# Will this change to a Trainium2 kernel pass its check?

The kernel runs 3 model parts in a row (llama1b, internvit, internlm) on the 8 cores of one Trainium2 chip. It is written with Tile and Bass and kept as a source tree under src/, which a build step joins into one file. The check builds it, runs it in the instruction-level simulator with the race detector on, and compares the outputs with a reference. The source before the change passes.

## The change

~~~diff
--- a/src/schedule.py
+++ b/src/schedule.py
@@ -17,8 +17,8 @@
          "T": attention.weights, "V": attention.values, "X": attention.mix_columns, "W": attention.output,
          "A": middle.residual, "E": middle.scale, "B": middle.spread}
 ATTEND1 = """
-    F0 Q0 F1 R0 F2 Q1 H0 F3 S0 R1 D0 Q2 H1 F4 R2 M0 S1 D1 Q3 H2 T0 M1 S2 V0 T1 Q4 R3 D2 H3 V1 M2 X0 S3 D3 T2 F5 V2 X1 R4 W0 X2 W1 W2 M3
-    Q5 H4 R5 T3 H5 S4 D4 A0 V3 M4 E0 S5 D5 T4 B0 X3 M5 V4 T5 W3 X4 V5 W4 X5 W5"""
+    F0 Q0 F1 R0 F2 Q1 H0 F3 S0 R1 Q2 D0 H1 R2 Q3 M0 H2 F4 R3 S1 T0 D1 Q4 H3 M1 S2 T1 D2 V0 R4 M2 V1 X0 S3 D3 T2 X1 W0 V2 W1 X2 M3 W2
+    H4 F5 S4 Q5 D4 R5 A0 T3 H5 M4 E0 S5 D5 T4 B0 V3 M5 V4 X3 T5 X4 W3 V5 W4 X5 W5"""
 LATE = {
     "L": tail.left, "a": tail.sum_left, "n": iv_front.norm, "p": iv_front.spread, "R": tail.right, "Y": tail.sum_right,
     "Q": iv_front.project, "v": iv_front.value_rows, "S": iv_attention.scores, "D": iv_attention.maxima, "M": iv_attention.max_rows,
@@ -81,7 +81,8 @@
             e.exchange.credit("hid free", [a.h4T[:], a.recv4[:]], [e.at["down"]])
             lm_mlp.clear(e)
 def llama_attention(e, pid):
-    e.stream.want(*plan.loads(e.ins), *iv_plan.loads(e.ins), *lm_plan.loads(e.ins))
+    loads = [*plan.loads(e.ins), *iv_plan.loads(e.ins), *lm_plan.loads(e.ins)]
+    e.stream.want(*loads[:13])
     consts.load_gains(e, ["llama1b_g_a"], e.nc.scalar)
     front.trig(e, 0)
     e.nc.scalar.preload_act_table_set("natural_log_exp_and_others")
@@ -95,6 +96,9 @@
         if step == "F1":
             consts.load_biases(e)
             consts.load_gains(e, [n for n in consts.GAINS if n != "llama1b_g_a"], e.nc.sync)
+        if step == "B0":
+            e.sp.wait(e.at["h0", "got"])
+            e.stream.want(*loads[13:])
         if step == "W0":
             middle.own(e, pid)
             consts.turn_biases(e)
~~~

## Review

The change reorders ATTEND1, splits the stream's want list at index 13, and adds a wait of e.sp on e.at["h0", "got"] at step B0. Which names do the step letters map to in src/schedule.py?

~~~text
$ cat -n src/schedule.py | sed -n '1,80p'
1	from src.common import consts
2	from src.common.env import Env
3	from src.common.names import BF
4	from src.common.sections import section
5	from src.common.rows import first_row
6	from src.internlm import front as lm_front
7	from src.internlm import mlp as lm_mlp
8	from src.internlm import plan as lm_plan
9	from src.internvit import attention as iv_attention
10	from src.internvit import front as iv_front
11	from src.internvit import middle as iv_middle
12	from src.internvit import mlp as iv_mlp
13	from src.internvit import plan as iv_plan
14	from src.internvit import tail as iv_tail
15	from src.llama import attention, front, middle, mlp, plan, tail
16	STEPS = {"F": front.turn, "Q": front.project, "R": front.rotary, "H": front.heads, "S": attention.scores, "D": attention.maxima, "M": attention.max_rows,
17	         "T": attention.weights, "V": attention.values, "X": attention.mix_columns, "W": attention.output,
18	         "A": middle.residual, "E": middle.scale, "B": middle.spread}
19	ATTEND1 = """
20	    F0 Q0 F1 R0 F2 Q1 H0 F3 S0 R1 D0 Q2 H1 F4 R2 M0 S1 D1 Q3 H2 T0 M1 S2 V0 T1 Q4 R3 D2 H3 V1 M2 X0 S3 D3 T2 F5 V2 X1 R4 W0 X2 W1 W2 M3
21	    Q5 H4 R5 T3 H5 S4 D4 A0 V3 M4 E0 S5 D5 T4 B0 X3 M5 V4 T5 W3 X4 V5 W4 X5 W5"""
22	LATE = {
23	    "L": tail.left, "a": tail.sum_left, "n": iv_front.norm, "p": iv_front.spread, "R": tail.right, "Y": tail.sum_right,
24	    "Q": iv_front.project, "v": iv_front.value_rows, "S": iv_attention.scores, "D": iv_attention.maxima, "M": iv_attention.max_rows,
25	    "T": iv_attention.weights, "V": iv_attention.values, "X": iv_attention.mix_columns, "W": iv_attention.output,
26	    "N": iv_middle.norm, "P": iv_middle.spread, "U": iv_mlp.up, "G": iv_mlp.down, "Z": iv_tail.run,
27	    "y": lm_front.norm, "z": lm_front.spread, "K": lm_mlp.up, "J": lm_mlp.down, "O": lm_mlp.rows_out,
28	}
29	HAND_OVER = "L1 L2 L3 L4 a0 n0 L5 R0 p0 R1 a1 n1 R2 p1 R3"
30	LAYER2 = """
31	    Q0 Q1 v0 S0 S1 D0 M0 D1 S2 T0 D2 M1 S3 T1 M2 D3 S4 D4 V0 M3 T2 V1 M4 T3 X0 X1 V2 W0 W1 X2 T4 V3 W2 V4 X3 X4 W3 W4 N0 R4 P0 N1 R5 P1
32	    U0 R6 G0 U1 Z0 Y2 Y3 Y0 y0 G1 z0 G2 Y1"""
33	LAYER3 = "G3 G4 K0 K1 Z1 Z2"
34	LAST = "J0 J1 O0 O1"
35	def run(tc, ins, outs):
36	    e = Env(tc, ins, outs)
37	    nc, a = tc.nc, e.arena
38	    pid = nc.sync.partition_id()
39	    y0, y1, y2 = (nc.dram_tensor(n, s, BF) for n, s in (("y0_all", [8, 112, 2048]), ("y1_all", [8, 112, 1024]), ("y2_all", [8, 16, 2048])))
40	    with section(e, "llama"):
41	        llama_attention(e, pid)
42	        llama_mlp(e)
43	        late(e, HAND_OVER)
44	    with section(e, "internvit"):
45	        late(e, LAYER2)
46	        e.exchange.to_rank0("y0", y0, a.y0[0:112, :], [y0, a.y0], [e.at["y0_all"]])
47	    store(e, pid, 0, y0)
48	    with section(e, "internlm"):
49	        late(e, LAYER3)
50	        e.exchange.to_rank0("y1", y1, a.y1[0:112, :], [y1, a.y1], [e.at["y1", i] for i in range(3)])
51	    store(e, pid, 1, y1)
52	    with section(e, "last"):
53	        late(e, LAST)
54	        e.exchange.to_rank0("y2", y2, a.y2[16:32, :], [y2, a.y2], [e.at["y2", side, q] for side in range(2) for q in range(2)])
55	    nc.sync.dma_start(out=outs[2][:, :].rearrange("(c i) n -> c i n", i=16), in_=y2[0:6], cond=pid < 1)
56	def late(e, order):
57	    a = e.arena
58	    table = e.nc.scalar.preload_act_table_set
59	    sends = {"L2": lambda: tail.send_left(e, 0), "L5": lambda: tail.send_left(e, 1), "R1": lambda: tail.send_right(e, 0, 2),
60	             "R3": lambda: tail.send_right(e, 2, 4), "W0": lambda: iv_attention.send(e, 0, 1), "W2": lambda: iv_attention.send(e, 1, 3),
61	             "G0": lambda: iv_mlp.send(e, 0, 1), "G2": lambda: iv_mlp.send(e, 1, 3), "G4": lambda: iv_mlp.send(e, 3, 5)}
62	    tables = {"N1": "gelu_apprx_tanh_and_others", "U1": "natural_log_exp_and_others", "y0": "silu_and_others"}
63	    for step in order.split():
64	        i = int(step[1])
65	        LATE[step[0]](e, i)
66	        if step in sends:
67	            sends[step]()
68	        if step in tables:
69	            table(tables[step])
70	        if step in ("R4", "R5", "R6"):
71	            tail.send_right(e, i, i + 1)
72	        if step == "L2":
73	            iv_front.ones(e)
74	        if step == "W4":
75	            iv_attention.send(e, 3, 5)
76	            e.stream.release("w2_qkvo", e.at["part2", 4, "pe"], e.at["qkv2", 1])
77	            e.exchange.credit("part2 free", [a.h3Tb[:]], [e.at[o, "sent"] for o in ("o20", "o21", "o23")])
78	        if step == "R6":
79	            for j in range(0, 8, 2):
80	                e.stream.release(("w_down", j), e.at["down"], e.at["h31", "got"])
~~~

These lines printed the letter table (F front.turn, W attention.output, A middle.residual, E middle.scale, B middle.spread) but not the changed function. What does llama_attention do at each step, and what do the lines after it do?

~~~text
$ cat -n src/schedule.py | sed -n '80,150p'
80	                e.stream.release(("w_down", j), e.at["down"], e.at["h31", "got"])
81	            e.exchange.credit("hid free", [a.h4T[:], a.recv4[:]], [e.at["down"]])
82	            lm_mlp.clear(e)
83	def llama_attention(e, pid):
84	    e.stream.want(*plan.loads(e.ins), *iv_plan.loads(e.ins), *lm_plan.loads(e.ins))
85	    consts.load_gains(e, ["llama1b_g_a"], e.nc.scalar)
86	    front.trig(e, 0)
87	    e.nc.scalar.preload_act_table_set("natural_log_exp_and_others")
88	    front.trig(e, 1)
89	    consts.fill(e)
90	    front.trig(e, 2)
91	    for step in ATTEND1.split():
92	        STEPS[step[0]](e, int(step[1]))
93	        if step in ("F0", "F1", "F2"):
94	            front.trig(e, 3 + int(step[1]))
95	        if step == "F1":
96	            consts.load_biases(e)
97	            consts.load_gains(e, [n for n in consts.GAINS if n != "llama1b_g_a"], e.nc.sync)
98	        if step == "W0":
99	            middle.own(e, pid)
100	            consts.turn_biases(e)
101	    through = [(lane.sem, lane.count) for lane in (e.pe, e.act, e.dve, e.pool)]
102	    e.stream.join(12, *through)
103	    e.stream.join(13, *through)
104	def llama_mlp(e):
105	    for j in range(8):
106	        mlp.hidden(e, 0, j)
107	        if j == 2:
108	            middle.residual(e, 1)
109	            middle.scale(e, 1)
110	        if j == 3:
111	            middle.spread(e, 1)
112	    for j in range(8):
113	        mlp.hidden(e, 1, j)
114	        if j == 0:
115	            tail.clear(e)
116	            iv_plan.fold(e, 0, [e.at["columns", 1]])
117	        if j == 4:
118	            iv_plan.fold(e, 1, [e.at["fold", 0]])
119	    e.at["hTB free"] = (e.pe.sem, e.pe.count)
120	    e.nc.scalar.preload_act_table_set("natural_log_exp_and_others")
121	def store(e, pid, i, y):
122	    for t in range(i, 6):
123	        r = first_row(t)
124	        dst = e.outs[i][128 * (t - i) : 128 * (t - i) + 128, :].rearrange("(c i) n -> c i n", i=16)
125	        e.nc.sync.dma_start(out=dst, in_=y[:, r : r + 16, :], cond=pid < 1)
~~~

The W0 step and the two joins at 102-103 were shown; the stream's definition was not among them. Where are the stream, exchange and lane classes, and the functions that set marks, in src/common?

~~~text
$ grep -rnE '^class |^    def |^def |"got"' src/common
src/common/norm.py:2:def inv_sqrt(e, out, x, scale, ready):
src/common/arena.py:80:class Arena:
src/common/arena.py:81:    def __init__(self, nc):
src/common/arena.py:86:    def __getattr__(self, name):
src/common/sections.py:4:def section(e, name):
src/common/banks.py:2:class Bank:
src/common/banks.py:3:    def __init__(self, ap):
src/common/banks.py:5:class Banks:
src/common/banks.py:6:    def __init__(self, nc):
src/common/banks.py:9:    def next(self, lane):
src/common/stream.py:1:class Stream:
src/common/stream.py:2:    def __init__(self, e, tensors, now):
src/common/stream.py:6:    def want(self, *loads):
src/common/stream.py:9:    def feed(self):
src/common/stream.py:22:    def tensor(self, key):
src/common/stream.py:25:    def release(self, key, *marks):
src/common/stream.py:28:    def join(self, slot, *marks):
src/common/lanes.py:1:class Lane:
src/common/lanes.py:2:    def __init__(self, tc, eng, name):
src/common/lanes.py:4:    def mark(self, ins):
src/common/lanes.py:8:    def settle(self):
src/common/lanes.py:10:    def wait(self, *marks):
src/common/lanes.py:15:class Gate:
src/common/lanes.py:16:    def __init__(self, tc, name, tensors):
src/common/lanes.py:18:    def raise_by(self, n):
src/common/rows.py:2:def first_row(t):
src/common/rows.py:4:def gather(e, bank, pieces, base=()):
src/common/rows.py:14:def columns(e, src, rows, blocks, ready, evacuate):
src/common/consts.py:8:def gain(e, name):
src/common/consts.py:11:def bias(e, name, rows=slice(0, 128)):
src/common/consts.py:14:def load_gains(e, names, queue):
src/common/consts.py:25:def load_biases(e):
src/common/consts.py:32:def turn_biases(e):
src/common/consts.py:38:def fill(e):
src/common/env.py:6:class Env:
src/common/env.py:7:    def __init__(self, tc, ins, outs):
src/common/env.py:18:    def gate(self, name, tensors):
src/common/exchange.py:4:class Exchange:
src/common/exchange.py:5:    def __init__(self, e):
src/common/exchange.py:7:    def send(self, name, out, src, tensors, after, repeat=None, rearrange=None, **sizes):
(44 lines in all)
~~~

Which load is the thirteenth entry of loads in src/llama/plan.py, and which come after it?

~~~text
$ cat -n src/llama/plan.py | sed -n '1,50p'
1	def view(slot, shape, at=0):
2	    n = 1
3	    for s in shape:
4	        n *= s
5	    names = "abcd"[: len(shape)]
6	    return slot[:, at : at + n].rearrange(f"p ({' '.join(names)}) -> p {' '.join(names)}", **dict(zip(names, shape)))
7	def features(w, k):
8	    return w.rearrange("(p k) n -> p k n", k=k)
9	def blocks(w):
10	    return w.rearrange("(k p) n -> p k n", p=128)
11	def x_tile(ins, t):
12	    return ("x", t), lambda s: [(s[:, 0:2048], ins["llama1b_x"][128 * t : 128 * t + 128, :])]
13	def loads(ins):
14	    w = lambda name: ins["llama1b_w_" + name]
15	    out = [
16	        x_tile(ins, 0),
17	        ("w_q", lambda s: [(view(s, [16, 256]), features(w("q")[:, :], 16))]),
18	        ("w_kv", lambda s: [(view(s, [16, 64], 1024 * i), features(w(c)[:, :], 16)) for i, c in enumerate("kv")]),
19	        *(x_tile(ins, t) for t in range(1, 6)),
20	        ("w_o", lambda s: [(view(s, [2, 2048]), blocks(w("o")[:, :]))]),
21	    ]
22	    for j in range(0, 8, 2):
23	        out += [(("w_" + c, j), lambda s, c=c, j=j: [(view(s, [16, 256]), features(w(c)[:, 128 * j : 128 * j + 256], 16))]) for c in ("gate", "up")]
24	    return out + [(("w_down", j), lambda s, j=j: [(view(s, [2, 2048]), blocks(w("down")[128 * j : 128 * j + 256, :]))]) for j in range(0, 8, 2)]
~~~

Counting lines 16 to 23 of src/llama/plan.py, the first thirteen loads are three, five x tiles, w_o, and w_gate and w_up for j 0 and 2; the fourteenth is w_gate for j 4. How does the stream assign slots, feed the list, and join marks to slots 12 and 13?

~~~text
$ cat -n src/common/stream.py | sed -n '1,50p'
1	class Stream:
2	    def __init__(self, e, tensors, now):
3	        self.e, self.tensors = e, tensors
4	        self.queue, self.free, self.slot_of, self.mark, self.n = [], [(s, ()) for s in range(now)], {}, {}, 0
5	        self.touched = set()
6	    def want(self, *loads):
7	        self.queue += loads
8	        self.feed()
9	    def feed(self):
10	        e = self.e
11	        while self.queue and self.free:
12	            key, parts = self.queue.pop(0)
13	            s, marks = self.free.pop(0)
14	            self.n += 1
15	            e.sp.wait(*marks)
16	            gate = e.gate(f"load{self.n}", [self.tensors[s]])
17	            for out, src in parts(self.tensors[s]):
18	                e.nc.sync.dma_start(out=out, in_=src).then_inc(gate.sem, 16)
19	                self.mark[key] = gate.raise_by(16)
20	            self.slot_of[key] = s
21	            self.touched.add(s)
22	    def tensor(self, key):
23	        self.touched.add(self.slot_of[key])
24	        return self.tensors[self.slot_of[key]]
25	    def release(self, key, *marks):
26	        self.free.append((self.slot_of[key], marks))
27	        self.feed()
28	    def join(self, slot, *marks):
29	        self.free.append((slot, marks))
30	        self.feed()
~~~

How do Lane.wait, mark and settle behave, and what does Gate.raise_by count, so that an extra wait on e.sp can be judged?

~~~text
$ cat -n src/common/lanes.py | sed -n '1,40p'
1	class Lane:
2	    def __init__(self, tc, eng, name):
3	        self.eng, self.name, self.sem, self.count, self.seen = eng, name, tc.alloc_semaphore(name), 0, {}
4	    def mark(self, ins):
5	        ins.then_inc(self.sem, 1)
6	        self.count += 1
7	        return self.sem, self.count
8	    def settle(self):
9	        self.wait((self.sem, self.count))
10	    def wait(self, *marks):
11	        for m in marks:
12	            if m is not None and self.seen.get(m[0].num, 0) < m[1]:
13	                self.eng.wait_ge(*m)
14	                self.seen[m[0].num] = m[1]
15	class Gate:
16	    def __init__(self, tc, name, tensors):
17	        self.sem, self.count, self.tensors = tc.alloc_semaphore(name), 0, tensors
18	    def raise_by(self, n):
19	        self.count += n
20	        return self.sem, self.count
~~~

How does the exchange set the got labels, and on which queue does a send run?

~~~text
$ cat -n src/common/exchange.py | sed -n '1,70p'
1	from concourse.replica_groups import get_cc_xor_peer_info
2	from src.common.names import ALL
3	ARRIVALS = 3 * 16 + 4 * 8
4	class Exchange:
5	    def __init__(self, e):
6	        self.e, self.first = e, True
7	    def send(self, name, out, src, tensors, after, repeat=None, rearrange=None, **sizes):
8	        e = self.e
9	        got, sent = e.gate("got_" + name, tensors[:1]), e.gate("sent_" + name, tensors[1:])
10	        e.pool.wait(*after)
11	        extra = dict(bir_kernel_barrier=ALL) if self.first else {}
12	        self.first = False
13	        kind = dict(repeat=repeat) if repeat else dict(rearrange=rearrange)
14	        e.nc.gpsimd.remote_dma_broadcast_einops(out, src, remote_sem=got.sem, local_sem=sent.sem, sizes=sizes or None, **kind, **extra)
15	        e.at[name, "got"] = got.raise_by(16)
16	        e.at[name, "sent"] = sent.raise_by(e.nc.gpsimd.remote_dma_broadcast_local_sem_inc)
17	    def credit(self, name, buffers, after):
18	        e = self.e
19	        gate, sent = e.gate("credit_" + name, []), e.gate("said_" + name, [])
20	        e.pool.wait(*after)
21	        word = e.nc.gpsimd.remote_sem_update_broadcast(gate.sem, sent.sem, replica_group_size=8, release=buffers)
22	        e.at[name] = gate.raise_by(word.ins.remote_sem_inc())
23	        e.at[name, "sent"] = sent.raise_by(word.ins.local_sem_inc())
24	    def to_rank0(self, name, out, src, tensors, after):
25	        e, g = self.e, self.e.nc.gpsimd
26	        got, sent = e.gate("got_" + name, tensors[:1]), e.gate("sent_" + name, tensors[1:])
27	        e.pool.wait(*after)
28	        for arm in g.switch_core_id(n=512):
29	            rank = arm.logical % 8
30	            if rank:
31	                to = get_cc_xor_peer_info(arm.logical, rank, node_id_4=arm.node_id_4)
32	                engines = bin(to.peer_dma_mask).count("1")
33	                assert engines == (16 if rank < 4 else 8)
34	                g.remote_dma(out[rank], src, got.sem, sent.sem, pid=to.peer_pid, routing_id=to.peer_routing_id, dma_engine_mask=to.peer_dma_mask)
35	                g.sem_inc(got.sem, ARRIVALS)
36	                if engines < 16:
37	                    g.sem_inc(sent.sem, 16 - engines)
38	            else:
39	                g.sem_inc(sent.sem, 16)
40	        e.at[name, "got"], e.at[name, "sent"] = got.raise_by(ARRIVALS), sent.raise_by(16)
41	        own = e.gate("own_" + name, tensors)
42	        e.act.wait(*after)
43	        e.nc.scalar.dma_start(out=out[0], in_=src).then_inc(own.sem, 16)
44	        e.at[name, "own"] = own.raise_by(16)
~~~

Step B0 calls middle.spread, and W0 calls middle.own. Where is the h0 message sent, what does it wait for, and which tiles does it write?

~~~text
$ cat -n src/llama/middle.py | sed -n '1,70p'
1	from src.common import rows
2	from src.common.consts import gain
3	from src.common.names import AF, AXIS, OP
4	from src.common.norm import inv_sqrt
5	from concourse import bass
6	def own(e, pid):
7	    nc, a = e.nc, e.arena
8	    gate = e.gate("own", [a.own])
9	    e.pool.wait(e.at["pick"], e.at["fills"])
10	    e.pool.settle()
11	    e.at["x1_zero"] = e.pool.mark(nc.gpsimd.memset(a.x1[32:64, :], 0.0))
12	    e.pool.wait(e.at["x1_zero"])
13	    e.sp.wait(e.at["fills"])
14	    for t in range(6):
15	        r = rows.first_row(t)
16	        nc.sync.dma_start(out=a.own[r : r + 16, :], in_=e.ins["llama1b_x"][bass.ds(pid * 16 + 128 * t, 16), :]).then_inc(gate.sem, 16)
17	        e.at["own"] = gate.raise_by(16)
18	def residual(e, half):
19	    nc, a, pe, act, dve = e.nc, e.arena, e.pe, e.act, e.dve
20	    rw = slice(64 * half, 64 * half + 48)
21	    recv = a.recvB if half else a.recvA
22	    pe.wait(*(e.at[f"o{3 * half + s}", "got"] for s in range(3)), e.at["pick"])
23	    dve.wait(e.at["own"], e.at["pick"], e.at["x1_zero"])
24	    sq = a.small[rw, 40:44]
25	    for q in range(4):
26	        cols = slice(512 * q, 512 * q + 512)
27	        b = e.banks.next(pe)
28	        dve.wait(rows.gather(e, b, [(3 * half + s, recv[:, s, cols]) for s in range(3)]))
29	        b.free = dve.mark(nc.vector.tensor_tensor(out=a.x1[rw, cols], in0=b.f[rw, :], in1=a.own[rw, cols], op=OP.add))
30	        act.wait(b.free)
31	        squared = act.mark(nc.scalar.activation(out=a.junk[rw, cols], in_=a.x1[rw, cols], func=AF.Square, accum_out=sq[:, q : q + 1]))
32	    e.at["sum", half] = (pe.sem, pe.count)
33	    dve.wait(squared)
34	    total = dve.mark(nc.vector.tensor_reduce(out=a.small[rw, 44:45], in_=sq, axis=AXIS.X, op=OP.add))
35	    e.at["rs1", half] = inv_sqrt_rows(e, a.small[rw, 45:46], a.small[rw, 44:45], rw, total)
36	def inv_sqrt_rows(e, out, x, rw, ready):
37	    nc, act = e.nc, e.act
38	    act.wait(ready)
39	    act.wait(act.mark(nc.scalar.activation(out=out, in_=x, func=AF.Ln, scale=1.0 / 2048, bias=e.arena.eps[rw, :])))
40	    return act.mark(nc.scalar.activation(out=out, in_=out, func=AF.Exp, scale=-0.5))
41	def scale(e, half):
42	    nc, a, act, dve = e.nc, e.arena, e.act, e.dve
43	    rw = slice(64 * half, 64 * half + 48)
44	    rs = a.small[rw, 45:46]
45	    before = e.at.get(("columns", half - 1))
46	    act.wait(e.at["rs1", half], before)
47	    dve.wait(e.at["rs1", half], before)
48	    e.at["left1", half] = act.mark(nc.scalar.activation(out=a.xn[rw, 0:1024], in_=a.x1[rw, 0:1024], func=AF.Copy, scale=rs))
49	    e.at["right1", half] = dve.mark(nc.vector.tensor_scalar(out=a.xn[rw, 1024:2048], in0=a.x1[rw, 1024:2048], scalar1=rs, scalar2=None, op0=OP.mult))
50	def spread(e, half):
51	    nc, a, dve = e.nc, e.arena, e.dve
52	    rw = slice(64 * half, 64 * half + 48)
53	    g = gain(e, "llama1b_g_m")
54	    dve.wait(e.at["llama1b_g_m"])
55	    def evacuate(b, k0, turned):
56	        dve.wait(turned)
57	        return dve.mark(nc.vector.tensor_tensor(
58	            out=a.hs[:, half, k0 : k0 + 8, :], in0=b.b[:].rearrange("p (k n) -> p k n", k=8)[:, :, 0:48],
59	            in1=g[:, k0 : k0 + 8].unsqueeze(2).broadcast_to([128, 8, 48]), op=OP.mult))
60	    last = rows.columns(e, a.xn, rw, 16, [e.at["left1", half], e.at["right1", half]], evacuate)
61	    e.at["columns", half] = (e.pe.sem, e.pe.count)
62	    dst = a.hTB if half else a.hTA
63	    e.exchange.send(f"h{half}", dst[:], a.hs[:, half].rearrange("p k n -> p (k n)"), [dst, a.hs], [last], repeat="R p f -> S p R f")
~~~

Slots are paired first-in first-out with a load list. Hazards so far: (a) an sp wait that never ends, (b) reused tiles under the new order, (c) banks. How do the front steps wait?

~~~text
$ cat -n src/llama/front.py | sed -n '1,80p'
1	from src.common.consts import gain
2	from src.common.norm import inv_sqrt
3	from src.common.names import AF, F32, OP
4	from src.llama.plan import view
5	def trig(e, t):
6	    a = e.arena
7	    gate = e.gate(f"trig{t}", [a.trig])
8	    for i, name in enumerate(("cos", "sin")):
9	        e.nc.scalar.dma_start(out=a.trig[:, i, t], in_=e.ins["llama1b_" + name][128 * t : 128 * t + 128, :]).then_inc(gate.sem, 16)
10	        e.at["trig", t] = gate.raise_by(16)
11	def turn(e, t):
12	    nc, a, pe, act, dve = e.nc, e.arena, e.pe, e.act, e.dve
13	    key = ("x", t)
14	    x = e.stream.tensor(key)[:, 0:2048]
15	    block, loaded = x.rearrange("p (f k) -> p k f", k=16), e.stream.mark[key]
16	    g = gain(e, "llama1b_g_a")
17	    for h in range(2):
18	        b = e.banks.next(pe)
19	        pe.wait(loaded, e.at["ident"])
20	        for k in range(8):
21	            ins = nc.tensor.transpose(out=b.b[:, 128 * k : 128 * k + 128], in_=block[:, 8 * h + k, :], identity=a.ident[:])
22	        turned = pe.mark(ins)
23	        dve.wait(turned, e.at["llama1b_g_a"], e.at.get(("qkv", t - 2)))
24	        b.free = e.at["xT", t, h] = dve.mark(nc.vector.tensor_tensor(
25	            out=a.xT[:, t % 2, 8 * h : 8 * h + 8, :], in0=b.b[:].rearrange("p (k n) -> p k n", n=128),
26	            in1=g[:, 8 * h : 8 * h + 8].unsqueeze(2).broadcast_to([128, 8, 128]), op=OP.mult))
27	    act.wait(loaded)
28	    ss, rs = a.small[:, t : t + 1], a.small[:, 8 + t : 9 + t]
29	    squared = act.mark(nc.scalar.activation(out=a.junk[:], in_=x, func=AF.Square, accum_out=ss))
30	    e.stream.release(key, turned, squared)
31	    e.at["rs", t] = inv_sqrt(e, rs, ss, 1.0 / 2048, squared)
32	def project(e, t):
33	    nc, a, pe, act = e.nc, e.arena, e.pe, e.act
34	    b = e.banks.next(pe)
35	    wq = view(e.stream.tensor("w_q"), [16, 256])
36	    wkv = view(e.stream.tensor("w_kv"), [2, 16, 64])
37	    pe.wait(e.stream.mark["w_q"])
38	    for k in range(16):
39	        pe.wait(e.at["xT", t, k // 8])
40	        nc.tensor.matmul(out=b.f[:, 0:256], lhsT=a.xT[:, t % 2, k, :], rhs=wq[:, k, :], start=k == 0, stop=k == 15)
41	    pe.wait(e.stream.mark["w_kv"])
42	    for k in range(16):
43	        ins = nc.tensor.matmul(out=b.f[:, 256:384], lhsT=a.xT[:, t % 2, k, :], rhs=wkv[:, :, k, :], start=k == 0, stop=k == 15)
44	    e.at["qkv", t] = pe.mark(ins)
45	    if t == 5:
46	        e.stream.release("w_q", e.at["qkv", t])
47	        e.stream.release("w_kv", e.at["qkv", t])
48	    act.wait(e.at["qkv", t], e.at["rs", t], e.at.get(("turned", t - 2)))
49	    rs = a.small[:, 8 + t : 9 + t]
50	    e.at["qk", t] = act.mark(nc.scalar.activation(out=a.qk[:, t % 2], in_=b.f[:, 0:320], func=AF.Copy, scale=rs))
51	    b.free = e.at["v", t] = act.mark(nc.scalar.activation(out=a.v[:, t, 0:64], in_=b.f[:, 320:384], func=AF.Copy, scale=rs))
52	def rotary(e, t):
53	    nc, a, dve, pool = e.nc, e.arena, e.dve, e.pool
54	    qk, ra, rb = a.qk[:, t % 2], a.rot_a, a.rot_b
55	    cos, sin = (a.trig[:, i, t, :] for i in range(2))
56	    pool.wait(e.at["qk", t], e.at["trig", t], e.at.get(("turned", t - 1)))
57	    nc.gpsimd.tensor_tensor(out=rb[:, :, 0:32], in0=qk[:, :, 32:64], in1=sin.unsqueeze(1).broadcast_to([128, 5, 32]), op=OP.mult)
58	    e.at["crossed", t] = pool.mark(nc.gpsimd.tensor_tensor(out=rb[:, :, 32:64], in0=qk[:, :, 0:32], in1=sin.unsqueeze(1).broadcast_to([128, 5, 32]), op=OP.mult))
59	    dve.wait(e.at["qk", t], e.at["trig", t], e.at.get(("turned", t - 1)))
60	    e.at["straight", t] = dve.mark(nc.vector.tensor_tensor(out=ra[:].rearrange("p h (a n) -> p h a n", a=2), in0=qk.rearrange("p h (a n) -> p h a n", a=2), in1=cos.unsqueeze(1).unsqueeze(1).broadcast_to([128, 5, 2, 32]), op=OP.mult))
61	def heads(e, t):
62	    nc, a, pe, dve = e.nc, e.arena, e.pe, e.dve
63	    ra, rb, out = a.rot_a, a.rot_b, a.turned[:, t % 2]
64	    dve.wait(e.at["straight", t], e.at["crossed", t], e.at.get(("qkT", t - 2)))
65	    nc.vector.tensor_tensor(out=out[:, :, 0:32], in0=ra[:, :, 0:32], in1=rb[:, :, 0:32], op=OP.subtract)
66	    e.at["turned", t] = dve.mark(nc.vector.tensor_tensor(out=out[:, :, 32:64], in0=ra[:, :, 32:64], in1=rb[:, :, 32:64], op=OP.add))
67	    b = e.banks.next(pe)
68	    pe.wait(e.at["turned", t])
69	    for h in range(5):
70	        ins = nc.tensor.transpose(out=b.b[0:64, 128 * h : 128 * h + 128], in_=a.turned[:, t % 2, h, :], identity=a.ident[:])
71	    e.at["qkT", t] = pe.mark(ins)
72	    here = slice(128 * t, 128 * t + 128)
73	    dve.wait(e.at["qkT", t])
74	    nc.vector.tensor_copy(out=a.qT[0:64, :, here], in_=b.b[0:64, 0:512].rearrange("p (h n) -> p h n", h=4))
75	    b.free = e.at["heads", t] = dve.mark(nc.vector.tensor_copy(out=a.kT[0:64, here], in_=b.b[0:64, 512:640]))
~~~

How do scores, maxima, max_rows, weights, values and mix_columns wait for the earlier readers of the tiles they write?

~~~text
$ cat -n src/llama/attention.py | sed -n '1,80p'
1	from src.common.names import AF, AXIS, OP
2	def scores(e, t):
3	    nc, a, pe = e.nc, e.arena, e.pe
4	    here, n = slice(128 * t, 128 * t + 128), 128 * (t + 1)
5	    pe.wait(e.at["heads", t], e.at["mask"])
6	    main = min(n, 512)
7	    per = 512 // main
8	    groups = [(list(range(h, h + per)), 0, main) for h in range(0, 4, per)]
9	    if n > 512:
10	        tail = n - 512
11	        groups += [(list(range(h, h + 512 // tail)), 512, n) for h in range(0, 4, 512 // tail)]
12	    e.at["scores", t] = []
13	    for hs, lo, hi in groups:
14	        b, w = e.banks.next(pe), hi - lo
15	        for i, h in enumerate(hs):
16	            o = b.f[:, i * w : (i + 1) * w]
17	            last = hi == n
18	            ins = nc.tensor.matmul(out=o, lhsT=a.qT[:, h, here], rhs=a.kT[:, lo:hi], start=True, stop=not last)
19	            if last:
20	                ins = nc.tensor.matmul(out=o[:, w - 128 : w], lhsT=a.ident[:], rhs=a.mask[:], start=False, stop=True)
21	        e.at["scores", t].append((b, pe.mark(ins), hs, lo, w))
22	def maxima(e, t):
23	    nc, a, dve = e.nc, e.arena, e.dve
24	    z, top = a.z[:, t % 2, :, 64], a.small[:, 24 + 8 * (t % 2) : 32 + 8 * (t % 2)]
25	    wide = t > 3
26	    dve.wait(e.at.get(("maxT", t - 2)))
27	    for b, m, hs, lo, w in e.at["scores", t]:
28	        dve.wait(m)
29	        at = (4 if lo else 0) + hs[0]
30	        dst = top[:, at : at + len(hs)] if wide else z[:, hs[0] : hs[-1] + 1]
31	        b.free = dve.mark(nc.vector.tensor_reduce(out=dst, in_=b.f[:, 0 : len(hs) * w].rearrange("p (h n) -> p h n", n=w), axis=AXIS.X, op=OP.max, negate=True))
32	    if wide:
33	        dve.wait(b.free)
34	        dve.mark(nc.vector.tensor_tensor(out=z, in0=top[:, 0:4], in1=top[:, 4:8], op=OP.min))
35	    e.at["max", t] = (dve.sem, dve.count)
36	def max_rows(e, t):
37	    nc, a, pe, act = e.nc, e.arena, e.pe, e.act
38	    b = e.banks.next(pe)
39	    pe.wait(e.at["max", t])
40	    for h in range(4):
41	        ins = nc.tensor.transpose(out=b.b[0:65, 128 * h : 128 * h + 128], in_=a.z[:, t % 2, h, :], identity=a.ident[:])
42	    e.at["maxT", t] = pe.mark(ins)
43	    act.wait(e.at["maxT", t], e.at["max", t])
44	    b.free = e.at["row", t] = act.mark(nc.scalar.copy(out=a.qT[64:65, :, 128 * t : 128 * t + 128], in_=b.b[64:65, 0:512].rearrange("p (h n) -> p h n", h=4)))
45	def weights(e, t):
46	    nc, a, pe, act = e.nc, e.arena, e.pe, e.act
47	    here = slice(128 * t, 128 * t + 128)
48	    pe.wait(e.at["row", t])
49	    act.wait(e.at.get(("values", t - 2)))
50	    for r in range(t + 1):
51	        b = e.banks.next(pe)
52	        ins = nc.tensor.matmul(out=b.f[:], lhsT=a.kT[:, 128 * r : 128 * r + 128], rhs=a.qT[:, :, here], start=True, stop=r < t)
53	        if r == t:
54	            ins = nc.tensor.matmul(out=b.f[:], lhsT=a.mask[:], rhs=a.ident[:].unsqueeze(1).broadcast_to([128, 4, 128]), start=False, stop=True)
55	        act.wait(pe.mark(ins))
56	        b.free = e.at["exp", t, r] = act.mark(nc.scalar.activation(out=a.pT[:, t % 2, r], in_=b.f[:].rearrange("p (h n) -> p h n", h=4), func=AF.Exp, scale=0.125))
57	def values(e, t):
58	    nc, a, pe, dve = e.nc, e.arena, e.pe, e.dve
59	    b = e.banks.next(pe)
60	    pe.wait(e.at["exp", t, t])
61	    for h in range(4):
62	        for r in range(t + 1):
63	            ins = nc.tensor.matmul(out=b.f[:, 65 * h : 65 * h + 65], lhsT=a.pT[:, t % 2, r, h, :], rhs=a.v[:, r, :], start=r == 0, stop=r == t)
64	    e.at["values", t] = pe.mark(ins)
65	    o = b.f[:, 0:260].rearrange("p (h n) -> p h n", h=4)
66	    inv = a.small[:, 16 + 4 * (t % 2) : 20 + 4 * (t % 2)].unsqueeze(2)
67	    dve.wait(e.at["values", t], e.at.get(("mix", t - 2)))
68	    dve.wait(dve.mark(nc.vector.reciprocal(out=inv, in_=o[:, :, 64:65])), e.at.get(("mixT", t - 2)))
69	    b.free = e.at["mix", t] = dve.mark(nc.vector.tensor_tensor(out=a.mix[:, t % 2], in0=o[:, :, 0:64], in1=inv.broadcast_to([128, 4, 64]), op=OP.mult))
70	def mix_columns(e, t):
71	    nc, a, pe, dve = e.nc, e.arena, e.pe, e.dve
72	    b = e.banks.next(pe)
73	    pe.wait(e.at["mix", t])
74	    for j in range(2):
75	        ins = nc.tensor.transpose(out=b.b[:, 128 * j : 128 * j + 128], in_=a.mix[:, t % 2, 2 * j : 2 * j + 2, :], identity=a.ident[:])
76	    e.at["mixT", t] = pe.mark(ins)
77	    dve.wait(e.at["mixT", t], e.at.get(("part", t - 2, "pe")))
78	    b.free = e.at["mixed", t] = dve.mark(nc.vector.tensor_copy(out=a.mixT[:, t % 2], in_=b.b[:, 0:256].rearrange("p (j n) -> p j n", j=2)))
79	def output(e, t):
80	    nc, a, pe = e.nc, e.arena, e.pe
~~~

Read so far: the get waits of front.py and of attention.py up to line 80 name t minus 2 or t minus 1, so the place of those steps in the new list has to be looked at; middle.scale gets columns with half minus 1, which is absent for half 0. How does output end, and where does it release w_o and send the o messages?

~~~text
$ cat -n src/llama/attention.py | sed -n '78,115p'
78	    b.free = e.at["mixed", t] = dve.mark(nc.vector.tensor_copy(out=a.mixT[:, t % 2], in_=b.b[:, 0:256].rearrange("p (j n) -> p j n", j=2)))
79	def output(e, t):
80	    nc, a, pe = e.nc, e.arena, e.pe
81	    wo = e.stream.tensor("w_o")[:].rearrange("p (j n) -> p j n", j=2)
82	    part = a.part[:, t % 3, :]
83	    pe.wait(e.at["mixed", t], e.stream.mark["w_o"])
84	    for q in range(4):
85	        b = e.banks.next(pe)
86	        for j in range(2):
87	            ins = nc.tensor.matmul(out=b.f[:], lhsT=a.mixT[:, t % 2, j, :], rhs=wo[:, j, 512 * q : 512 * q + 512], start=j == 0, stop=j == 1)
88	        m = e.at["part", t, "pe"] = pe.mark(ins)
89	        lane, copy = ((e.act, nc.scalar.copy), (e.dve, nc.vector.tensor_copy))[q == 1]
90	        lane.wait(m, e.at.get((f"o{t - 3}", "sent")))
91	        b.free = e.at["part", t, q] = lane.mark(copy(out=part[:, 512 * q : 512 * q + 512], in_=b.f[:]))
92	    if t == 5:
93	        e.stream.release("w_o", m)
94	    dst = a.recvB if t > 2 else a.recvA
95	    after = [e.at["part", t, q] for q in range(4)]
96	    e.exchange.send(f"o{t}", dst[:, t % 3, :], part, [dst, a.part], after, rearrange="R (S i) n -> S (R i) n", i=16)
~~~

Banks pass from one step to another in emission order, so the new order moves them. How does Banks.next choose a bank and wait for its free mark?

~~~text
$ cat -n src/common/banks.py | sed -n '1,40p'
1	from src.common.names import BF, F32
2	class Bank:
3	    def __init__(self, ap):
4	        self.f, self.b, self.free = ap, ap.bitcast(BF), None
5	class Banks:
6	    def __init__(self, nc):
7	        self.tensor = nc.alloc_psum_tensor("banks", [128, 8, 512], F32)
8	        self.ring, self.n = [Bank(self.tensor[:, i, :]) for i in range(8)], 0
9	    def next(self, lane):
10	        b = self.ring[self.n % 8]
11	        assert b.free != "held", f"bank {self.n % 8} is taken again before its reader is known"
12	        self.n += 1
13	        lane.wait(b.free)
14	        b.free = "held"
15	        return b
~~~

Does the changed kernel pass the check?

## Verdict

1. The change reorders ATTEND1, queues 13 loads first, and queues the rest after sp waits for h0 got.
2. Deadlock: sp stalls until the ranks send h0. The x tiles, w_q, w_kv, w_o, gains (schedule.py 97) and own rows (middle.py 14-16) are issued on sp before that wait. The h0 send (middle.py 63) is emitted before it and waits on earlier marks. No cycle.
3. Slots: stream.py 9-30 pairs slots and loads first-in first-out. Releases still run x0 to x5, w_q, w_kv, w_o, 12, 13, so the pairs of slot and load stay.
4. Lost waits through get: each named step is still emitted first. Q2 follows H0 and Q5 follows H3; F4 follows Q2; D5 follows M3; T5 follows V3; V2 follows X0 and V5 follows X3; X2 follows W0 and X5 follows W3; R5 follows H4.
5. Banks: from an S to its D at most 6 are taken from the ring (S2 4 plus T1 2, S4 5 plus Q5 1, S5 6), within 8 (banks.py 8-15).
6. The heaviest risk, step 4, comes out closed.

Forecast: passes.

## The check

~~~text
tile_stack_llama1b_internvit_internlm.py: 30 modules, 1260 lines
Relative error of output 0 in the simulator: 4.035e-03
Relative error of output 1 in the simulator: 5.367e-03
Relative error of output 2 in the simulator: 6.607e-03
1 passed
~~~

## What the pass rests on

The check passed with the new order and the sp wait, yet a pass shows no cause. Of the orders read, H0 ahead of Q2 matters because the change brought Q2 forward and front.py line 48 uses get, which drops the wait in silence when H0 comes later. Does moving Q2 alone ahead of H0 open the qk tile to a race?

The new list emits H0 before Q2. Project reads the turned 0 label with get at front.py line 48, so that ACT waits before it overwrites qk slot 0. The Pool product of R0 at lines 57 and 58 reads that slot. With Q2 ahead of H0 the label does not exist, get gives None, and ACT waits for qkv 2 and rs 2, neither of which includes the Pool product crossed 0. The race detector should report the ACT write against the Pool read.

~~~diff
--- a/src/schedule.py
+++ b/src/schedule.py
@@ -17,7 +17,7 @@
          "T": attention.weights, "V": attention.values, "X": attention.mix_columns, "W": attention.output,
          "A": middle.residual, "E": middle.scale, "B": middle.spread}
 ATTEND1 = """
-    F0 Q0 F1 R0 F2 Q1 H0 F3 S0 R1 Q2 D0 H1 R2 Q3 M0 H2 F4 R3 S1 T0 D1 Q4 H3 M1 S2 T1 D2 V0 R4 M2 V1 X0 S3 D3 T2 X1 W0 V2 W1 X2 M3 W2
+    F0 Q0 F1 R0 F2 Q1 Q2 H0 F3 S0 R1 D0 H1 R2 Q3 M0 H2 F4 R3 S1 T0 D1 Q4 H3 M1 S2 T1 D2 V0 R4 M2 V1 X0 S3 D3 T2 X1 W0 V2 W1 X2 M3 W2
     H4 F5 S4 Q5 D4 R5 A0 T3 H5 M4 E0 S5 D5 T4 B0 V3 M5 V4 X3 T5 X4 W3 V5 W4 X5 W5"""
 LATE = {
     "L": tail.left, "a": tail.sum_left, "n": iv_front.norm, "p": iv_front.spread, "R": tail.right, "Y": tail.sum_right,
~~~

The build should succeed, and the simulator should stop with a RaceCondition on the qk tile, between the ACT copy of Q2 into slot 0 and the Pool multiply of R0 that reads slot 0.

~~~text
tile_stack_llama1b_internvit_internlm.py: 30 modules, 1260 lines
E   concourse.bass_interp.WorkerRaceCondition: Worker process crashed during simulation: 1 (exit code 1), 2 (exit code 1), 3 (exit code 1), 4 (exit code 1), 5 (exit code 1), 6 (exit code 1), 7 (exit code 1), 8 (exit code 1)
E   Worker 1 raised bass_rust.RaceCondition: Single-core race (core 0)
E   WRITE(timed_kernel/qk_142) without proper synchronization with prior op READ(timed_kernel/qk_142) which is Pool instruction #23, but this WRITE is only synchronized with Pool instructions through #22.
E   Prior Instruction I-349 :  PL TensorTensor wait:S[trig0]>=32 out=[dt.float32@timed_kernel/rot_b_144_set:[[320, 128], [64, 5], [1, 32]]] in=[dt.float32@timed_kernel/qk_142_set+32:[[640, 128], [64, 5], [1, 32]], dt.bfloat16@timed_kernel/trig_146_set+192:[[576, 128], [0, 5], [1, 32]]] op=AluOpType.mult  layer=timed_kernel
E   Current Instruction I-456 : ACT Activation wait:S[act]>=11 out=[dt.float32@timed_kernel/qk_142_set:[[640, 128], [1, 320]]] in=[dt.float32@banks_set:[[4096, 128], [1, 320]], 0, dt.float32@timed_kernel/small_114_set+10:[[48, 128], [1, 1]], 0] func=ActivationFunctionType.Copy  update:S[act]++1 layer=timed_kernel
E   Prior READ AP: PhysicalAccessPattern(ap=[[640, 128], [64, 5], [1, 32]], offset=32, dtype=dt.float32, dynamic_ap_info=None, memref='timed_kernel/qk_142', memsetref='timed_kernel/qk_142_set', shape_register=None, bass_ap=None)
E   Current WRITE AP: PhysicalAccessPattern(ap=[[640, 128], [1, 320]], offset=0, dtype=dt.float32, dynamic_ap_info=None, memref='timed_kernel/qk_142', memsetref='timed_kernel/qk_142_set', shape_register=None, bass_ap=None)
E   Shadow view of prior READ:158
E   Shadow view of current WRITE:147
E   Prior Instruction Traceback:
E     File "test_sim_stack_llama1b_internvit_internlm.py", line 1161, in test_tile_stack_llama1b_internvit_internlm
E       _rtest()
E     File "test_sim_stack_llama1b_internvit_internlm.py", line 867, in test_tile_stack_llama1b_internvit_internlm
E       _ret = tile_stack_llama1b_internvit_internlm_kernel(tc, ins, outs)
E     File "src/main.py:6, in tile_stack_llama1b_internvit_internlm_kernel
E       schedule__run(tc, ins, outs)
E     File "src/schedule.py:41, in schedule__run
E       schedule__llama_attention(e, pid)
E     File "src/schedule.py:93, in schedule__llama_attention
E       schedule__STEPS[step[0]](e, int(step[1]))
E     File "src/llama/front.py:57, in llama_front__rotary
E       nc.gpsimd.tensor_tensor(out=rb[:, :, 0:32], in0=qk[:, :, 32:64], in1=sin.unsqueeze(1).broadcast_to([128, 5, 32]), op=common_names__OP.mult)
E   Current Instruction Traceback:
E     File "test_sim_stack_llama1b_internvit_internlm.py", line 1161, in test_tile_stack_llama1b_internvit_internlm
E       _rtest()
E     File "test_sim_stack_llama1b_internvit_internlm.py", line 867, in test_tile_stack_llama1b_internvit_internlm
E       _ret = tile_stack_llama1b_internvit_internlm_kernel(tc, ins, outs)
E     File "src/main.py:6, in tile_stack_llama1b_internvit_internlm_kernel
E       schedule__run(tc, ins, outs)
E     File "src/schedule.py:41, in schedule__run
E       schedule__llama_attention(e, pid)
E     File "src/schedule.py:93, in schedule__llama_attention
E       schedule__STEPS[step[0]](e, int(step[1]))
E     File "src/llama/front.py:50, in llama_front__project
E       e.at["qk", t] = act.mark(nc.scalar.activation(out=a.qk[:, t % 2], in_=b.f[:, 0:320], func=common_names__AF.Copy, scale=rs))
E   caused by RuntimeError: in instruction I-456: OpDebugInfo(OpDebugInfoData { op_name: None, tensorizer_id: None, filename: Some("tile_stack_llama1b_internvit_internlm.py"), lineno: Some(943), bass_funcname: Some("llama_front__project"), kernel_name: Some("test_tile_stack_llama1b_internvit_internlm:timed_kernel"), 
E   (The other workers' errors are in this exception's `raised`, and on stderr.)
1 failed
~~~

## Why

The new ATTEND1 still emits H0 before Q2. In src/llama/front.py, Pool's products in R0 read qk slot 0 and the last marks crossed 0; H0 makes DVE wait for crossed 0 and marks turned 0; Q2 makes ACT wait for turned 0 before it overwrites the slot. With Q2 moved ahead of H0, get returned None, and the run ended in a RaceCondition: ACT's write of qk against Pool's read. That run does not separate the label's wait from the PE wait for turned 0 inside H0, which the move also put after Q2. Neither run isolates the later loads or the sp wait for h0 got, emitted after the h0 send.

With H0 listed before Q2, the source and the changed kernel passed; with Q2 listed before H0, qk raced.

Read before the verdict: src/schedule.py:1-80, src/schedule.py:80-150, src/llama/plan.py:1-50, src/common/stream.py:1-50, src/common/lanes.py:1-40, src/common/exchange.py:1-70, src/llama/middle.py:1-70, src/llama/front.py:1-80, src/llama/attention.py:1-80, src/llama/attention.py:78-115, src/common/banks.py:1-40.
